# Will this change to a Trainium2 kernel pass its check?

The kernel runs 3 model parts in a row (olmo, olmoed, whisper) on the 8 cores of one Trainium2 chip. It is written with Tile and Bass and kept as a source tree under src/, which a build step joins into one file. The check builds it, runs it in the instruction-level simulator with the race detector on, and compares the outputs with a reference. The source before the change passes.

## The change

~~~diff
--- a/src/common/layout.py
+++ b/src/common/layout.py
@@ -22,7 +22,7 @@
     ],
     [
         TILE(0) + NORM,
-        [("heads", 576), ("x", 384), ("squares", 768), ("sums", 768), ("mean", 384), ("var", 384), ("inv", 384), ("hid_T", 960), ("high", 384), ("low", 384), ("nat", 512)],
+        [("heads", 576), ("x", 384), ("squares", 768), ("sums", 768), ("share", 512), ("mean", 384), ("var", 384), ("inv", 384), ("hid_T", 960), ("high", 384), ("low", 384), ("nat", 512)],
         [("even", 2560), ("odd", 2560), ("mixed", 1920)],
     ],
 ]
--- a/src/common/order.py
+++ b/src/common/order.py
@@ -15,4 +15,10 @@
 def chain(*stages):
     for stage in stages:
         yield from stage
+def warmth(arena, bank, data):
+    while True:
+        out = arena.bank(bank, [data.shape[0], data.shape[1]])
+        for _ in range(4):
+            arena.nc.tensor.matmul(out[:], arena.consts.ident[:], data, start=True, stop=True)
+            yield 400, 0
 
--- a/src/olmo/config.py
+++ b/src/olmo/config.py
@@ -8,8 +8,8 @@
 TURN_BANKS = (4, 5)
 GAP_OUT = 4000
 GAP_FEED = 600
-GAP_SEND, GAP_SETTLE = 4000, 4000
+GAP_SEND, GAP_SETTLE = 8500, 8500
 CREDIT = 16
 CREDITS = {"own0": 9}
-SETTLE_CREDITS = {"partials": 1, "own0": 2}
+SETTLE_CREDITS = {"partials": 2, "own0": 4}
 
--- a/src/olmoed/config.py
+++ b/src/olmoed/config.py
@@ -1,11 +1,11 @@
 from src.common.heads import HeadsConfig
 EPS = 1e-5
 BANKS = {"qk0": 6, "v0": 7, "row": 7, "qT": 7, "kT": 7, "pT0": 7, "sums0": 6, "mix0": 7, "y0": 6}
-HEADS = HeadsConfig(eps=EPS, scale=0.088388348, gap=4000, gap_mix=4500, banks=BANKS)
+HEADS = HeadsConfig(eps=EPS, scale=0.088388348, gap=6500, gap_mix=4500, banks=BANKS)
 LANE_BANKS = (6, 7)
 EXPERTS = 4
 GAP_SEND = 4000
-CREDITS = {"ss": 2, "mix0": 1, "own0": 26, "partials": 0}
+CREDITS = {"ss": 3, "mix0": 2, "own0": 26, "partials": 0}
 GAP = 300
 WAIT = 2700
 
--- a/src/schedule.py
+++ b/src/schedule.py
@@ -1,6 +1,6 @@
 from src.common.arena import Arena, Lane
 from src.common.consts import ENGINES, P
-from src.common.order import chain, finish, weave
+from src.common.order import chain, finish, warmth, weave
 from src.common.rope import tables
 from src.common.stream import Stream
 from src.common.transpose import to_natural
@@ -71,10 +71,11 @@
         vec3.flip(0)
         mine = block.settle()
         nat = arena.sb("nat_2", [P, 2048])
-        finish(last.enter(mine))
-        side = weave(last.attend(), to_natural(arena, (4, 5), last.input, nat))
-        finish(side)
+        warm = warmth(arena, 5, made[0][0][:].rearrange("p h a e -> p (h a e)"))
+        weave(last.enter(mine), warm)
+        side = chain(to_natural(arena, (4,), last.input, nat), warm)
+        weave(last.attend(), side)
         nc.scalar.dma_start(out=outs[1], in_=nat[:])
-        finish(chain(last.cross(memory), last.feed(outs[2])))
+        weave(chain(last.cross(memory), last.feed(outs[2])), warm)
         arena.close()
 
--- a/src/whisper/block.py
+++ b/src/whisper/block.py
@@ -38,12 +38,12 @@
         self.input = self.send(mine)
         self.own = self.arena.sb("own_3", [P, 2, c.T], F32)
         self.nc.vector.tensor_copy(self.own[:], mine[:, :, : c.T])
-        yield 300, 2500
+        yield 300, 3000
     def attend(self):
         lane, nc, v = self.lane, self.nc, self.vec
         expect_heads(lane)
         h = layer_norm(lane, self.x, self.sums, v("g_a"), v("b_a"))
-        yield 300, 0
+        yield 300, 2400
         heads = yield from self_attention(lane, h, self.wt, {"q": v("b_q"), "k": v("b_k")}, self.bias_v, self.q_self, (0, 1, 2, 3, 7))
         y = yield from project_heads(lane, heads, self.wt["o"])
         expect_own(lane, "x_all_3", c.T)
@@ -51,12 +51,12 @@
             self.wt[k].done()
         add_own(nc, self.own, y, v("b_o"))
         self.send_own()
-        yield 1500, 2500
+        yield 1500, 3000
     def cross(self, memory):
         lane, v = self.lane, self.vec
         expect_partials(lane)
         h = layer_norm(lane, self.x, self.sums, v("g_c"), v("b_c"))
-        yield 300, 0
+        yield 300, 2400
         partial = yield from cross_attention(lane, h, self.wt["cq"], v("b_cq"), self.q_cross, memory)
         mixed = yield from merge(lane, partial)
         expect_own(lane, "x_all_3", c.T)
@@ -65,12 +65,12 @@
         self.wt["co"].done()
         add_own(self.nc, self.own, y, v("b_co"))
         self.send_own()
-        yield 2000, 2500
+        yield 2000, 3000
     def feed(self, out):
         lane, v = self.lane, self.vec
         h = layer_norm(lane, self.x, self.sums, v("g_m"), v("b_m"))
         terms = split_own(lane, self.own, v("b_down"))
-        yield 300, 0
+        yield 300, 2400
         every = yield from feed(lane, h, self.wt, v("b_up"))
         finish(lane, every, terms, out)
 
--- a/src/whisper/cross.py
+++ b/src/whisper/cross.py
@@ -9,7 +9,7 @@
     nc, T, arena = lane.nc, c.T, lane.arena
     split_queries(nc, q, heads_T(lane, 5, wq, lambda k: h[:, k, :], T), bias_q)
     wq.done()
-    yield 1800, 300
+    yield 1800, 800
     partial = arena.sb("partial.0", [T, WORDS + 2 * c.HEADS], F32)
     low = partial[:, WORDS + c.HEADS :]
     out, weights, turned = arena.bank(6, [T, c.HEADS, 64]), [], []
--- a/src/whisper/ffn.py
+++ b/src/whisper/ffn.py
@@ -24,7 +24,7 @@
             nc.tensor.matmul(a[:], hid[:, f, :], w["down"][f][:, n * 512 : n * 512 + a.shape[1]], start=f == 0, stop=f == HID - 1)
     w["down"].done()
     every = send_partials(lane, accs, mine, "rs_in_3", c.T)
-    yield 5000, 4000
+    yield 5000, 3500
     return every
 def split_own(lane, own, bias):
     nc = lane.nc
--- a/src/whisper/norm.py
+++ b/src/whisper/norm.py
@@ -19,13 +19,14 @@
     return exchange["x"][:].rearrange("p r (m t) -> p (r m) t", m=2), exchange["sums"]
 def layer_norm(lane, x, sums, gain, bias):
     nc, T, half = lane.nc, c.T, c.KT // 2
+    share = lane.sb("share", [c.OWNERS, P], F32)
+    nc.gpsimd.memset(share[:], 1.0 / c.D)
     total = lane.bank("V", [P, 2, T])
-    flat = total[:].rearrange("p i t -> p (i t)")
-    nc.tensor.matmul(flat, lane.consts.ones32[: c.OWNERS, :], sums[: c.OWNERS, :], start=True, stop=True)
+    nc.tensor.matmul(total[:].rearrange("p i t -> p (i t)"), share[:], sums[: c.OWNERS, :], start=True, stop=True)
     mean, var, inv = (lane.sb(n, [P, 1, T], F32) for n in ("mean", "var", "inv"))
-    nc.vector.tensor_scalar(mean[:, 0, :], total[:, 0, :], 1.0 / c.D, None, op0=ALU.mult)
+    nc.vector.tensor_copy(mean[:, 0, :], total[:, 0, :])
     nc.vector.tensor_tensor(var[:], mean[:], mean[:], op=ALU.mult)
-    nc.vector.scalar_tensor_tensor(var[:, 0, :], total[:, 1, :], 1.0 / c.D, var[:, 0, :], op0=ALU.mult, op1=ALU.subtract)
+    nc.vector.tensor_tensor(var[:, 0, :], total[:, 1, :], var[:, 0, :], op=ALU.subtract)
     nc.scalar.activation(inv[:], var[:], ACT.Ln, bias=lane.consts.eps(c.EPS))
     nc.scalar.activation(inv[:], inv[:], ACT.Exp, scale=-0.5)
     t, h = lane.arena.sb("ln_t", [P, c.KT, T]), lane.arena.sb("ln_h", [P, c.KT, T])
~~~

## Review

The diff adds a generator warmth to src/common/order.py that loops for ever and calls arena.bank, and it replaces finish by weave in src/schedule.py. This look reads src/common/order.py to ask how weave treats a side generator that never ends.

~~~text
$ cat -n src/common/order.py | sed -n '1,20p'
1	def weave(main, side=None):
2	    budget = 0
3	    for _, gap in main:
4	        budget += gap
5	        while side is not None and budget > 0:
6	            step = next(side, None)
7	            if step is None:
8	                side = None
9	            else:
10	                budget -= max(step[0], 150)
11	    return side
12	def finish(side):
13	    for _ in side or ():
14	        pass
15	def chain(*stages):
16	    for stage in stages:
17	        yield from stage
~~~

weave in src/common/order.py:5-10 advances the side while the budget is positive, and line 11 hands it back at the end of main, so an endless side is harmless there, but an unfinished to_natural or a half-filled bank tile may remain. This look asks how arena.bank, called by warmth, places its tiles.

~~~text
$ cat -n src/common/arena.py | sed -n '1,80p'
1	from contextlib import ExitStack
2	from math import prod
3	import concourse.bass as bass
4	from src.common.consts import AXIS_X, BF16, F32, P, Consts
5	from src.common.exchange import Line
6	from src.common.layout import SLOT_BYTES, SLOTS, build_plan
7	BANK_BYTES = 2048
8	SIZES = {BF16: 2, F32: 4}
9	class Arena:
10	    def __init__(self, tc):
11	        self.tc, self.nc = tc, tc.nc
12	        self.plan, self.ring_at = build_plan()
13	        self.stack = ExitStack()
14	        self.sbuf = self.stack.enter_context(tc.tile_pool(name="sbuf", bufs=1))
15	        self.psum = self.stack.enter_context(tc.tile_pool(name="psum", bufs=1, space=bass.MemoryType.PSUM))
16	        self.made, self.line = 0, Line(tc)
17	        self.consts = Consts(self)
18	    def _tile(self, pool, name, shape, dtype, offset):
19	        self.made += 1
20	        name = f"{name.replace('.', '_l')}_{self.made}"
21	        return pool.tile(shape, dtype, name=name, tag=name, offset=offset)
22	    def sb(self, name, shape, dtype=BF16):
23	        at, size = self.plan[name]
24	        assert prod(shape[1:]) * SIZES[dtype] <= size, (name, shape)
25	        return self._tile(self.sbuf, name, shape, dtype, at)
26	    def slot(self, i):
27	        assert i < SLOTS
28	        return self._tile(self.sbuf, f"slot{i}", [P, SLOT_BYTES // 2], BF16, self.ring_at + i * SLOT_BYTES)
29	    def bank(self, n, shape, dtype=F32, banks=1):
30	        assert prod(shape[1:]) * SIZES[dtype] <= banks * BANK_BYTES, shape
31	        return self._tile(self.psum, f"bank{n}", shape, dtype, n * BANK_BYTES)
32	    def close(self):
33	        self.stack.close()
34	class Lane:
35	    def __init__(self, arena, index, banks, stream, credits):
36	        self.arena, self.tc, self.nc, self.consts = arena, arena.tc, arena.nc, arena.consts
37	        self.index, self.banks, self.axis = index, dict(zip("UV", banks)), AXIS_X
38	        self.stream, self.credits, self.line = stream, credits, arena.line
39	    def sb(self, name, shape, dtype=BF16):
40	        return self.arena.sb(f"{name}.{self.index}", shape, dtype)
41	    def bank(self, which, shape, dtype=F32):
42	        return self.arena.bank(self.banks[which], shape, dtype)
43	    def close(self, i=0):
44	        part = self.line.exchange.parts[i]
45	        self.line.exchange.close(i)
46	        for name, tile in part.items():
47	            if name in self.credits:
48	                probe = self.arena.sb("probe", [1, 1], F32)
49	                self.stream.allow(self.credits[name], self.nc.gpsimd.tensor_copy(probe[:], first(tile)))
50	def first(tile):
51	    ap = tile[:1]
52	    while len(ap.shape) > 2:
53	        ap = ap[:, 0]
54	    return ap[:, :1]
~~~

order.py:5-10 leaves open whether a side is complete when main ends. The diff removes finish(side) before nat is sent out, so this look reads src/schedule.py to ask what made holds and what runs before and after the hunk.

~~~text
$ cat -n src/schedule.py | sed -n '1,80p'
1	from src.common.arena import Arena, Lane
2	from src.common.consts import ENGINES, P
3	from src.common.order import chain, finish, weave
4	from src.common.rope import tables
5	from src.common.stream import Stream
6	from src.common.transpose import to_natural
7	from src.common.vectors import Vectors, load_all
8	from src.olmo import config as olmo_config
9	from src.olmo import plan as olmo_plan
10	from src.olmo import stages as olmo
11	from src.olmoed import config as olmoed_config
12	from src.olmoed import stages as olmoed
13	from src.whisper import block as whisper
14	from src.whisper import config as whisper_config
15	from src.whisper import memory as whisper_memory
16	from src.whisper import plan as whisper_plan
17	ORDERED = {ENGINES.PE, ENGINES.Activation, ENGINES.DVE, ENGINES.Pool, ENGINES.SP}
18	def load_rope(arena, w1, w2):
19	    raw = [arena.sb(n, [P, 3, 64]) for n in ("cos_raw", "sin_raw")]
20	    gains = arena.sb("gain_rows", [1, 2, 512])
21	    loads = []
22	    for i, (w, part) in enumerate(((w1, slice(0, 2)), (w2, slice(2, 3)))):
23	        loads += [(t[:, part, :], w[k].rearrange("(g p) e -> p g e", p=P)) for k, t in zip(("cos", "sin"), raw)]
24	        loads += [(gains[:, i, 256 * j : 256 * (j + 1)], w[k].unsqueeze(0)) for j, k in enumerate(("g_qn", "g_kn"))]
25	    load_all(arena.tc, arena.nc.scalar, loads, [*raw, gains], "rope")
26	    return lambda i: tables(arena, i, 5, gains[:, i // 2, :], *(t[:, i, :] for t in raw))
27	def run(tc, ins, outs):
28	    nc = tc.nc
29	    layers = {n: {k.removeprefix(n + "_"): v for k, v in ins.items() if k.startswith(n + "_")} for n in ("olmo", "olmoed", "whisper")}
30	    w1, w2, w3 = layers.values()
31	    with tc.manual_schedule(engines=ORDERED):
32	        arena = Arena(tc)
33	        stream, vec, vec3 = Stream(arena), Vectors(arena, 1), Vectors(arena, 2)
34	        pid = nc.vector.partition_id()
35	        x_nat = [olmo.load_x(arena, w1, 0)]
36	        table = load_rope(arena, w1, w2)
37	        lane = lambda i, banks, credits: Lane(arena, i, banks, stream, credits)
38	        weights = olmo_plan.attention_weights(stream, w1)
39	        memory = whisper_memory.Memory(arena, stream, w3, vec)
40	        blocks = olmo_plan.glu_blocks(stream, w1)
41	        block = olmoed.Block(arena, lane(0, olmoed_config.LANE_BANKS, olmoed_config.CREDITS), stream, w2, vec)
42	        stream.allow(3)
43	        x_nat.append(olmo.load_x(arena, w1, 1))
44	        for name, src in (("olmo_g_a2", w1["g_a2"]), ("olmo_g_m2", w1["g_m2"]), ("olmoed_g_a", w2["g_a"]), ("olmoed_g_m", w2["g_m"]), ("whisper_b_ck", w3["b_ck"])):
45	            vec.add(name, src)
46	        gates = arena.sb("gates", [P, olmoed_config.EXPERTS])
47	        vec.load(nc.sync, [(gates, w2["gates"]), (memory.bias, w3["b_cv"].partition_broadcast(P))])
48	        stream.allow(olmo_config.CREDIT - 3)
49	        values, made = [arena.sb(f"values_{i}", [P, 256]) for i in range(3)], []
50	        def aside():
51	            vec.flip(5)
52	            made.append(table(2))
53	            yield 300, 0
54	        first = olmo.Layer(arena, lane(0, olmo_config.LANE_BANKS, olmo_config.CREDITS), vec)
55	        side = weave(first.attend(x_nat, weights, [lambda: table(0), lambda: table(1)], values[:2], aside()), memory.fill())
56	        a, b = (olmo.TokenTile(first, g) for g in range(2))
57	        lanes = [lane(i, olmo_config.SETTLE_BANKS, c) for i, c in enumerate((olmo_config.SETTLE_CREDITS, {}))]
58	        finish(weave(a.feed(blocks, olmo_config.GAP_FEED), chain(first.attend_second(), side or ())))
59	        side = weave(chain(a.send(lanes[0]), a.settle(lanes[0])), b.feed(blocks, 0))
60	        finish(weave(block.attend(a.x, made[0], values[2:], pid), side))
61	        pause = lambda: iter([(olmoed_config.WAIT, 0)])
62	        stores = [olmo.store(arena, t, g, outs[0], (6, 7)) for g, t in enumerate((a, b))]
63	        last = whisper.Block(arena, lane(1, whisper_config.BANKS, whisper_config.CREDITS), stream, w3, vec3)
64	        last.load()
65	        side = chain(b.send(lanes[1]), pause(), b.settle(lanes[1]), *stores)
66	        finish(weave(block.experts(gates), side))
67	        whisper_plan.add_vectors(vec3, w3, whisper_plan.own_columns(nc.sync))
68	        vec3.load(nc.sync)
69	        last.prepare()
70	        finish(block.send())
71	        vec3.flip(0)
72	        mine = block.settle()
73	        nat = arena.sb("nat_2", [P, 2048])
74	        finish(last.enter(mine))
75	        side = weave(last.attend(), to_natural(arena, (4, 5), last.input, nat))
76	        finish(side)
77	        nc.scalar.dma_start(out=outs[1], in_=nat[:])
78	        finish(chain(last.cross(memory), last.feed(outs[2])))
79	        arena.close()
~~~

arena.py:18-31 places tiles at fixed plan offsets and bank numbers, and schedule.py:52 and 60 show made[0] as the rope table handed to block.attend. The next question is which bytes that table and the new tile share occupy in src/common/layout.py, and which other names lie there.

~~~text
$ cat -n src/common/layout.py | sed -n '1,75p'
1	PAGE = 4096
2	SLOT_BYTES = 8192
3	SLOTS = 16
4	FIXED = [("ident", 256), ("mask", 256), ("ones", 256), ("ones32", 512), ("ident32", 512), ("scalars", 32), ("probe", 32), ("pick_2", 32), ("pick_4", 32)]
5	FIXED += [("vec_1", 128), ("vec_2", 352), ("mem_kT", 4608), ("mem_v", 3840)]
6	FIXED += [(f"{k}_{i}", 1024) for i in range(3) for k in ("cos_table", "sin_table")]
7	FIXED += [("kT_1", 1024), ("kT_2", 512)] + [(f"values_{i}", 512) for i in range(3)] + [("own", 1024), ("own_out", 512), ("gates", 32)]
8	ROT = [("rot_0", 1024), ("rot_1", 1024), ("qT", 1024)]
9	HEADS = [("pT_0", 512), ("pT_1", 1024), ("mixT_0", 512), ("mixT_1", 512)]
10	TILE = lambda g: [(f"{n}_{g}", 512) for n in ("yg", "sq", "row")]
11	NORM = [("log", 512), ("rbc", 256), ("part0", 1024), ("part1", 1024)]
12	LANES = [
13	    [
14	        ROT + [("rope_a", 1024), ("rope_b", 1024)],
15	        ROT + [("ss_rows", 512)],
16	        ROT + HEADS + [("probs_0", 512), ("probs_1", 1024)],
17	        ROT + HEADS + [("recip_0", 1024), ("recip_1", 1024)],
18	        TILE(0) + TILE(1) + NORM,
19	        [("sq_a", 1024), ("sq_b", 1024)],
20	        [("kT", 576), ("v", 640), ("shifted", 1920), ("weights", 960), ("weightsT", 960), ("inverse", 1920)],
21	        [("cross_0", 1536), ("cross_1", 1536), ("cross_2", 1536), ("crossT_0", 1152), ("crossT_1", 1152), ("partial", 704)],
22	    ],
23	    [
24	        TILE(0) + NORM,
25	        [("heads", 576), ("x", 384), ("squares", 768), ("sums", 768), ("mean", 384), ("var", 384), ("inv", 384), ("hid_T", 960), ("high", 384), ("low", 384), ("nat", 512)],
26	        [("even", 2560), ("odd", 2560), ("mixed", 1920)],
27	    ],
28	]
29	SMALL = [
30	    [("ss_all", 512), ("rows_0", 512), ("rows_1", 512), ("ss", 32), ("factors", 32), ("scales", 32), ("top", 32), ("r", 32), ("factor", 32)],
31	    [("rows_0", 512), ("all_sums", 768), ("top", 32), ("merge_top", 96), ("merge_sum", 96), ("merge_w", 160), ("merge_s", 160), ("merge_r", 96)],
32	]
33	GLU = [("clamped", 1024), ("sig", 1024), ("pre", 1024), ("hid", 512), ("hidT_0", 512), ("hidT_1", 512)]
34	PAGES = [
35	    ["x_nat_0", "mix_all_0", "rs_out_0", "mix_all_2", "rs_out_2", "nat_2", "rs_out_3"],
36	    ["x_nat_1", "mix_all_1", "rs_out_1", "nat_0"],
37	    ["y_all_0", "rs_in_0", "h_all_2"],
38	    ["y_all_1", "rs_in_1", "nat_1"],
39	    ["y2_all_0", "rs_in_2"],
40	    ["y2_all_1", "out_all"],
41	    [["xT_1"]],
42	    [],
43	    ["hT_2", "x4T"],
44	]
45	OVER_PAGES = {
46	    1: [("mix_all_3", 4608), ("x_all_3", 3072), ("ln_t", 1920), ("ln_h", 1920), ("partials", 5440)],
47	    6: [("bias_v", 640), ("q_self", 960), ("q_cross", 960), ("own_3", 768), ("rs_in_3", 4096)],
48	    8: [("cos_raw", 384), ("sin_raw", 384), ("gain_rows", 2048), ("vec_rows_1", 256), ("vec_rows_2", 256), ("bias_cv", 640)],
49	}
50	def build_plan():
51	    plan = {}
52	    def put(entries, at, suffix=""):
53	        for name, size in entries:
54	            plan[name + suffix] = (at, size)
55	            at += -(-size // 32) * 32
56	        return at
57	    at = put(FIXED + GLU, 0)
58	    for lane, groups in enumerate(LANES):
59	        at = put(SMALL[lane], at, f".{lane}")
60	        at = max(put(group, at, f".{lane}") for group in groups)
61	    for i, names in enumerate(PAGES):
62	        end = put(OVER_PAGES.get(i, ()), at)
63	        assert end <= at + PAGE * (len(PAGES) - i)
64	        for name in names:
65	            put([(name, PAGE)] if isinstance(name, str) else [(name[0], 2 * PAGE)], at)
66	        at += PAGE
67	    return plan, at
~~~

The diff of schedule.py shows that enter, attend, cross and feed would now be woven with warmth in bank 5, while nat is stored right after attend. This look asks which yields the four stages of src/whisper/block.py give, and which stages stand between them.

~~~text
$ cat -n src/whisper/block.py | sed -n '1,78p'
1	from src.common.consts import F32, P
2	from src.whisper import config as c
3	from src.whisper import plan
4	from src.whisper.cross import cross_attention, expect_partials, merge
5	from src.whisper.ffn import feed, finish, split_own
6	from src.whisper.norm import expect_own, layer_norm, send_own
7	from src.whisper.project import accumulate, add_own
8	from src.whisper.selfattn import expect_heads, project_heads, self_attention
9	class Block:
10	    def __init__(self, arena, lane, stream, w, vec):
11	        self.arena, self.lane, self.nc, self.stream, self.w = arena, lane, arena.nc, stream, w
12	        self.vec = lambda k: vec[f"whisper_{k}"]
13	    def load(self):
14	        s, w = self.stream, self.w
15	        at = plan.own_columns(self.nc.sync)
16	        self.wt = {k: s.k_tiles(w[f"w_{k}"]) for k in ("q", "k", "v")}
17	        self.wt["o"] = plan.self_out(s, w["w_o"], at)
18	        self.wt["cq"] = s.k_tiles(w["w_cq"])
19	        self.wt["co"] = plan.cross_out(s, w["w_co"], at)
20	        self.wt |= {k: s.k_tiles(w[f"w_{k}"]) for k in ("up", "down")}
21	    def prepare(self):
22	        nc = self.nc
23	        self.bias_v = self.arena.sb("bias_v", [P, c.COLS])
24	        self.q_self, self.q_cross = (self.arena.sb(n, [P, c.HEADS, c.T]) for n in ("q_self", "q_cross"))
25	        nc.sync.dma_start(out=self.bias_v[:], in_=self.w["b_v"].partition_broadcast(P))
26	        for q in (self.q_self, self.q_cross):
27	            nc.gpsimd.memset(q[:], 0.0)
28	    def send(self, x):
29	        x, self.sums = send_own(self.lane, x)
30	        self.x = x[:, : c.KT, : c.T]
31	        return x
32	    def send_own(self):
33	        x = self.lane.sb("x", [P, 2, c.T])
34	        self.nc.vector.tensor_copy(x[:], self.own[:])
35	        self.send(x)
36	    def enter(self, mine):
37	        expect_own(self.lane, "x4T", P)
38	        self.input = self.send(mine)
39	        self.own = self.arena.sb("own_3", [P, 2, c.T], F32)
40	        self.nc.vector.tensor_copy(self.own[:], mine[:, :, : c.T])
41	        yield 300, 2500
42	    def attend(self):
43	        lane, nc, v = self.lane, self.nc, self.vec
44	        expect_heads(lane)
45	        h = layer_norm(lane, self.x, self.sums, v("g_a"), v("b_a"))
46	        yield 300, 0
47	        heads = yield from self_attention(lane, h, self.wt, {"q": v("b_q"), "k": v("b_k")}, self.bias_v, self.q_self, (0, 1, 2, 3, 7))
48	        y = yield from project_heads(lane, heads, self.wt["o"])
49	        expect_own(lane, "x_all_3", c.T)
50	        for k in ("q", "k", "v"):
51	            self.wt[k].done()
52	        add_own(nc, self.own, y, v("b_o"))
53	        self.send_own()
54	        yield 1500, 2500
55	    def cross(self, memory):
56	        lane, v = self.lane, self.vec
57	        expect_partials(lane)
58	        h = layer_norm(lane, self.x, self.sums, v("g_c"), v("b_c"))
59	        yield 300, 0
60	        partial = yield from cross_attention(lane, h, self.wt["cq"], v("b_cq"), self.q_cross, memory)
61	        mixed = yield from merge(lane, partial)
62	        expect_own(lane, "x_all_3", c.T)
63	        y = lane.bank("U", [P, 2, c.T])
64	        accumulate(self.nc, y, [(self.wt["co"][k], mixed[:, k, :]) for k in range(c.KT)])
65	        self.wt["co"].done()
66	        add_own(self.nc, self.own, y, v("b_co"))
67	        self.send_own()
68	        yield 2000, 2500
69	    def feed(self, out):
70	        lane, v = self.lane, self.vec
71	        h = layer_norm(lane, self.x, self.sums, v("g_m"), v("b_m"))
72	        terms = split_own(lane, self.own, v("b_down"))
73	        yield 300, 0
74	        every = yield from feed(lane, h, self.wt, v("b_up"))
75	        finish(lane, every, terms, out)
~~~

The diff shows cross.py altering its yield after heads_T(lane, 5, ...), which is also the bank of warmth. This look asks which banks src/whisper/cross.py takes, and whether a yield lies between taking bank 5 and the last use of it.

~~~text
$ cat -n src/whisper/cross.py | sed -n '1,65p'
1	from src.common.consts import ACT, ALU, AXIS_X, BF16, CORES, F32, P
2	from src.common.exchange import ROWS
3	from src.common.transpose import flip
4	from src.whisper import config as c
5	from src.whisper.memory import TILES
6	from src.whisper.project import heads_T, split_queries
7	WORDS = c.COLS // 2
8	def cross_attention(lane, h, wq, bias_q, q, memory):
9	    nc, T, arena = lane.nc, c.T, lane.arena
10	    split_queries(nc, q, heads_T(lane, 5, wq, lambda k: h[:, k, :], T), bias_q)
11	    wq.done()
12	    yield 1800, 300
13	    partial = arena.sb("partial.0", [T, WORDS + 2 * c.HEADS], F32)
14	    low = partial[:, WORDS + c.HEADS :]
15	    out, weights, turned = arena.bank(6, [T, c.HEADS, 64]), [], []
16	    def score(j):
17	        s = arena.bank(2 * (j % 3), [T, c.FRAMES], banks=2)
18	        rows, e = (P if j < 4 else 64), arena.sb(f"cross_{j % 3}.0", [T, c.FRAMES])
19	        for r, n in ((0, 512), (512, 256)):
20	            nc.tensor.matmul(s[:, r : r + n], q[:rows, j, :], memory.kT[:rows, j // 2, r : r + n], start=True, stop=True)
21	        top = low[:, j : j + 1]
22	        nc.vector.reduce_max(top, s[:], axis=AXIS_X)
23	        nc.vector.tensor_scalar(top, top, -c.SCALE, None, op0=ALU.mult)
24	        nc.scalar.activation(e[:], s[:], ACT.Exp, bias=top, scale=c.SCALE, accum_out=partial[:, WORDS + j : WORDS + j + 1])
25	        weights.append(e)
26	    def turn(j):
27	        eT = arena.sb(f"crossT_{j % 2}.0", [P, TILES, T])
28	        blocks = [weights[j][:, r * P : (r + 1) * P] for r in range(TILES)]
29	        flip(arena, 7, blocks, eT[:], nc.scalar.copy)
30	        turned.append(eT)
31	    def value(j):
32	        for r in range(TILES):
33	            nc.tensor.matmul(out[:, j, :], turned[j][:, r, :], memory.v[:, r, j, :], start=r == 0, stop=r == TILES - 1)
34	    for j in range(3):
35	        score(j)
36	    for j in range(c.HEADS + 1):
37	        if j < c.HEADS:
38	            turn(j)
39	        if j + 3 < c.HEADS:
40	            score(j + 3)
41	        if j:
42	            value(j - 1)
43	    nc.vector.tensor_copy(partial[:, :WORDS].bitcast(BF16).rearrange("t (h e) -> t h e", h=c.HEADS), out[:])
44	    yield 5000, 0
45	    return partial
46	def expect_partials(lane):
47	    lane.line.expect({"partials": lane.arena.sb("partials", [c.T, CORES, WORDS + 2 * c.HEADS], F32)})
48	def merge(lane, partial):
49	    nc, T, arena, H = lane.nc, c.T, lane.arena, c.HEADS
50	    x = lane.line.exchange
51	    every = x["partials"]
52	    x.gather("partials", partial[:], ROWS)
53	    lane.close()
54	    yield 0, 3000
55	    pairs = every[:].rearrange("t (g b) w -> t g b w", b=2)
56	    sums, low = pairs[:, :, :, WORDS : WORDS + H], pairs[:, :, :, WORDS + H :]
57	    top, total = (lane.sb(n, [T, c.GROUPS, 1, H], F32) for n in ("merge_top", "merge_sum"))
58	    w = lane.sb("merge_w", [T, c.GROUPS, 2, H], F32)
59	    wide = lambda t: t[:].to_broadcast([T, c.GROUPS, 2, H])
60	    nc.vector.tensor_tensor(top[:, :, 0, :], low[:, :, 0, :], low[:, :, 1, :], op=ALU.min)
61	    nc.vector.tensor_tensor(w[:], wide(top), low, op=ALU.subtract)
62	    nc.scalar.activation(w[:], w[:], ACT.Exp)
63	    scaled = lane.sb("merge_s", [T, c.GROUPS, 2, H], F32)
64	    nc.vector.tensor_tensor(scaled[:], w[:], sums, op=ALU.mult)
65	    nc.vector.tensor_tensor(total[:, :, 0, :], scaled[:, :, 0, :], scaled[:, :, 1, :], op=ALU.add)
~~~

cross.py:10 takes bank 5, and cross.py:17 takes banks=2 from 4 at j=2, so a warmth tile in bank 5 that is suspended between two of its four matmuls could be superseded and then written again. This look asks which yields and banks src/whisper/selfattn.py adds to the budget of attend.

~~~text
$ cat -n src/whisper/selfattn.py | sed -n '1,75p'
1	from src.common.consts import ACT, ALU, AXIS_X, CORES, F32, P
2	from src.common.exchange import ROWS
3	from src.common.transpose import flip
4	from src.whisper import config as c
5	from src.whisper.project import accumulate, heads_T, split_queries
6	def self_attention(lane, h, w, bias, bias_v, q, banks):
7	    nc, T, arena, k = lane.nc, c.T, lane.arena, lane.consts
8	    x = lambda j: h[:, j, :]
9	    split_queries(nc, q, heads_T(lane, banks[0], w["q"], x, T), bias["q"])
10	    keys = heads_T(lane, banks[1], w["k"], x, T)
11	    kT, v = lane0(arena, "kT", [P, 3, T]), lane0(arena, "v", [T, c.COLS])
12	    nc.vector.tensor_tensor(kT[:, :2, :], keys[:, :2, :], bias["k"][:, :2].unsqueeze(2).to_broadcast([P, 2, T]), op=ALU.add)
13	    nc.vector.tensor_scalar(kT[:64, 2, :], keys[:64, 2, :], bias["k"][:64, 2:3], None, op0=ALU.add)
14	    values = arena.bank(banks[2], [T, c.COLS])
15	    for j in range(c.KT):
16	        nc.tensor.matmul(values[:], x(j), w["v"][j], start=j == 0, stop=j == c.KT - 1)
17	    nc.vector.tensor_tensor(v[:], values[:], bias_v[:T], op=ALU.add)
18	    yield 5000, 500
19	    s = arena.bank(banks[3], [T, c.HEADS, T])
20	    for j in range(c.HEADS):
21	        rows = P if j < 4 else 64
22	        nc.tensor.matmul(s[:, j, :], k.ident[:T, :T], k.mask[:T, :T], start=True, stop=False)
23	        nc.tensor.matmul(s[:, j, :], q[:rows, j, :], kT[:rows, j // 2, :], start=False, stop=True)
24	    top, shifted, e = lane.sb("top", [T, c.HEADS], F32), lane0(arena, "shifted", [T, c.HEADS, T], F32), lane0(arena, "weights", [T, c.HEADS, T])
25	    nc.vector.reduce_max(top[:], s[:], axis=AXIS_X)
26	    nc.vector.tensor_tensor(shifted[:], s[:], top[:].unsqueeze(2).to_broadcast([T, c.HEADS, T]), op=ALU.subtract)
27	    nc.scalar.activation(e[:], shifted[:], ACT.Exp, scale=c.SCALE)
28	    yield 700, 1800
29	    eT = lane0(arena, "weightsT", [T, c.HEADS, T])
30	    flip(arena, banks[4], [e[:, j, :] for j in range(c.HEADS)], eT[:], nc.scalar.copy)
31	    yield 300, 500
32	    sums, mix = arena.bank(banks[0], [P, c.HEADS, T]), arena.bank(banks[1], [P, c.HEADS, T])
33	    nc.tensor.matmul(sums[:].rearrange("p h t -> p (h t)"), k.ones[:T, :], eT[:].rearrange("p h t -> p (h t)"), start=True, stop=True)
34	    for j in range(c.HEADS):
35	        a, m = c.PARTS[j // 2]
36	        nc.tensor.matmul(mix[:m, j, :], v[:, a : a + m], eT[:, j, :], start=True, stop=True)
37	    inverse, heads = lane0(arena, "inverse", [P, c.HEADS, T], F32), lane.sb("heads", [P, 3, T])
38	    nc.gpsimd.memset(heads[64:, 2, :], 0.0)
39	    nc.scalar.activation(inverse[:], sums[:], ACT.Ln)
40	    nc.scalar.activation(inverse[:], inverse[:], ACT.Exp, scale=-1.0)
41	    for rows, which, n in ((slice(0, 64), slice(0, 5, 2), 3), (slice(64, 128), slice(1, 4, 2), 2)):
42	        nc.vector.tensor_tensor(heads[rows, :n, :], mix[rows, which, :], inverse[rows, which, :], op=ALU.mult)
43	    return heads
44	def expect_heads(lane):
45	    lane.line.expect({"heads": lane.arena.sb("mix_all_3", [P, CORES, 3 * c.T])})
46	def lane0(arena, name, shape, dtype=None):
47	    return arena.sb(f"{name}.0", shape, dtype) if dtype else arena.sb(f"{name}.0", shape)
48	def project_heads(lane, heads, wo):
49	    T = c.T
50	    x = lane.line.exchange
51	    every = x["heads"]
52	    x.gather("heads", heads[:].rearrange("p i t -> p (i t)"), ROWS)
53	    lane.close()
54	    yield 500, 3000
55	    steps = [(wo[0][:n, i, g], every[:n, 2 * g, i * T : (i + 1) * T]) for g in range(c.GROUPS) for i, (_, n) in enumerate(c.PARTS)]
56	    y = lane.bank("U", [P, 2, T])
57	    accumulate(lane.nc, y, steps)
58	    wo.done()
59	    return y
~~~

schedule.py:75 hands attend the side to_natural, and the diff drops finish(side) before nat leaves at schedule.py:77. This look asks how many steps of which cost to_natural in src/common/transpose.py takes, so that its end and the phase of warmth can be counted.

~~~text
$ cat -n src/common/transpose.py | sed -n '1,50p'
1	from src.common.consts import BF16, P
2	def flip(arena, bank, blocks, out, copy):
3	    nc, rows, n = arena.nc, blocks[0].shape[0], blocks[0].shape[1]
4	    t = arena.bank(bank, [P, len(blocks), rows], BF16)
5	    for j, b in enumerate(blocks):
6	        nc.tensor.transpose(t[:n, j, :], b, arena.consts.ident[:rows, :rows])
7	    copy(out, t[:n])
8	def tiles_of(view, first, count):
9	    return [view[:, j * P : (j + 1) * P] for j in range(first, first + count)]
10	def to_channels(arena, banks, natural, out, tiles=16):
11	    copies = (arena.nc.scalar.copy, arena.nc.vector.tensor_copy)
12	    for i, k in enumerate(range(0, tiles, 8)):
13	        n = min(8, tiles - k)
14	        flip(arena, banks[i % len(banks)], tiles_of(natural, k, n), out[:, k : k + n, :], copies[i % 2])
15	        yield 70 * n, 0
16	def to_natural(arena, banks, xT, out, tokens=P, tiles=16):
17	    for i, k in enumerate(range(0, tiles, 8)):
18	        n = min(8, tiles - k)
19	        bank = arena.bank(banks[i % len(banks)], [P, n, P], BF16)
20	        for j in range(n):
21	            arena.nc.tensor.transpose(bank[:tokens, j, :], xT[:, k + j, :], arena.consts.ident[:])
22	        yield 70 * n, 0
23	        arena.nc.scalar.copy(out[:, k * P : (k + n) * P].rearrange("t (j p) -> t j p", j=n), bank[:tokens])
~~~

block.py:45-54 and cross.py:10-54 showed some budgets and banks of the main stages but not those in helpers. This look greps src/whisper for yields, bank calls, flips and heads_T, asking which further places take bank 5 or 4 and what gap comes before each.

~~~text
$ grep -rnE 'yield|bank\(|flip\(|heads_T|BANKS|sb\("(sum|share|x)|share' src/whisper
src/whisper/selfattn.py:5:from src.whisper.project import accumulate, heads_T, split_queries
src/whisper/selfattn.py:9:    split_queries(nc, q, heads_T(lane, banks[0], w["q"], x, T), bias["q"])
src/whisper/selfattn.py:10:    keys = heads_T(lane, banks[1], w["k"], x, T)
src/whisper/selfattn.py:14:    values = arena.bank(banks[2], [T, c.COLS])
src/whisper/selfattn.py:18:    yield 5000, 500
src/whisper/selfattn.py:19:    s = arena.bank(banks[3], [T, c.HEADS, T])
src/whisper/selfattn.py:28:    yield 700, 1800
src/whisper/selfattn.py:30:    flip(arena, banks[4], [e[:, j, :] for j in range(c.HEADS)], eT[:], nc.scalar.copy)
src/whisper/selfattn.py:31:    yield 300, 500
src/whisper/selfattn.py:32:    sums, mix = arena.bank(banks[0], [P, c.HEADS, T]), arena.bank(banks[1], [P, c.HEADS, T])
src/whisper/selfattn.py:54:    yield 500, 3000
src/whisper/selfattn.py:56:    y = lane.bank("U", [P, 2, T])
src/whisper/norm.py:11:    total = lane.bank("V", [1, 2, T])
src/whisper/norm.py:15:    sums = lane.sb("sums", [1, 2 * T], F32)
src/whisper/norm.py:22:    total = lane.bank("V", [P, 2, T])
src/whisper/cross.py:6:from src.whisper.project import heads_T, split_queries
src/whisper/cross.py:10:    split_queries(nc, q, heads_T(lane, 5, wq, lambda k: h[:, k, :], T), bias_q)
src/whisper/cross.py:12:    yield 1800, 300
src/whisper/cross.py:15:    out, weights, turned = arena.bank(6, [T, c.HEADS, 64]), [], []
src/whisper/cross.py:17:        s = arena.bank(2 * (j % 3), [T, c.FRAMES], banks=2)
src/whisper/cross.py:29:        flip(arena, 7, blocks, eT[:], nc.scalar.copy)
src/whisper/cross.py:44:    yield 5000, 0
src/whisper/cross.py:54:    yield 0, 3000
src/whisper/cross.py:78:        bank = arena.bank((4, 5)[i], [P, c.KT // 2, T])
src/whisper/config.py:11:BANKS = (6, 7)
src/whisper/config.py:12:MEMORY_BANKS = (6, 7)
src/whisper/project.py:3:def heads_T(lane, bank, w, x, n):
src/whisper/project.py:4:    out = lane.arena.bank(bank, [P, 3, n])
src/whisper/memory.py:15:    def bank(self):
src/whisper/memory.py:17:        return c.MEMORY_BANKS[self.turn % 2]
src/whisper/memory.py:26:                flip(arena, self.bank(), tiles_of(w[rt % 3], i * half, half), part[:, :, rt * P : (rt + 1) * P], copy)
src/whisper/memory.py:27:                yield 400, 0
src/whisper/memory.py:33:                out = arena.bank(self.bank(), [P, n])
src/whisper/memory.py:37:                        yield 1300, 0
src/whisper/memory.py:39:                yield 1300, 0
src/whisper/memory.py:42:            out = arena.bank(self.bank(), [P, c.COLS])
src/whisper/memory.py:47:            yield 1700, 0
src/whisper/block.py:33:        x = self.lane.sb("x", [P, 2, c.T])
src/whisper/block.py:41:        yield 300, 2500
src/whisper/block.py:46:        yield 300, 0
(54 lines in all)
~~~

No later bank 5 owner sits in selfattn.py, and counting 400 per step puts warmth at step 34 after attend, 40 before heads_T, and 42 after the 800 gap: a half-used bank 5 tile when cross.py:17 allocates banks 4 and 5. The question is how lib/concourse treats overlapping tiles and later use of the superseded one.

~~~text
$ grep -rnE 'overlap|released|[Dd]eadlock|stale|def (release|tile)\b' lib/concourse/tile.py
(library or docs, not printed)
~~~

In lib/concourse/tile.py the pattern hit line 93, a text on slot state and deadlock, and line 1581, the definition of tile. This look reads around line 1581 to ask whether a new tile over the same bytes waits for the last access of the old one, and what a later matmul on the old one does.

~~~text
$ cat -n lib/concourse/tile.py | sed -n '1581,1660p'
(library or docs, not printed)
~~~

That the score tile reaches into bank 5 rests on cross.py:17-19, with FRAMES and banks=2. This look searches docs for what is said of tiles at the same offset, asking whether the later use of a superseded tile is refused, stalls or is only ordered.

~~~text
$ grep -rnE '[Dd]eadlock|same (offset|bytes|slot)|overlapping tile|use after|after release|is released' docs
(library or docs, not printed)
~~~

The docs page 02-tile.md, line 206, answers the question: where a manual schedule fixes the written order of an engine, the compile ends in a deadlock when the slot an instruction waits for is freed solely by an instruction written after it on that same engine. The lines near tile.py:1581 decided nothing. The value of c.FRAMES, the bytes of ident and the life of the rope table were not confirmed further. The question for the check is whether the half-used bank 5 tile stops the build.

## Verdict

1. The change weaves the endless warmth into enter, attend, cross and feed. Each bank 5 tile of warmth gets four matmuls, with a yield of 400 after each; weave (order.py:5-10) can suspend it after any of them.
2. Before, to_natural had ended before cross, so nothing outside cross held bank 5 there.
3. enter yields 3000: 8 steps. In attend, 2400 covers both to_natural steps (560 each, transpose.py:22) and 4 warm steps, so nat is complete. The gaps 500, 1800, 500, 3000 and 3000, with the budget carried over, give 1, 4, 2, 7 and 8.
4. The 2400 of cross gives 6 steps: 40, a tile boundary. heads_T in bank 5 (cross.py:10) is safe.
5. The changed 800 gives 2 steps: 42, so a tile is left with two of four matmuls. score(2) then takes banks 4 and 5 (cross.py:17); its second matmul writes columns 512 to 768, in bank 5. The gap at cross.py:44 is 0. Only at cross.py:54 does warmth resume with matmuls three and four on its old tile.
6. The score matmul on PE waits for the old tile's slot, which a later PE matmul frees: a cycle that Tile refuses as a deadlock.
7. Open: share brings its lane 1 group to 6400 bytes, below the 7040 of the third group, so nothing behind the groups moves (layout.py:60); the rope table is in FIXED with its own bytes (layout.py:6). GAP and credit changes and the norm rounding stay open, unread, and weigh less.

Forecast: deadlock.

## The check

~~~text
tile_stack_olmo_olmoed_whisper.py: 30 modules, 1333 lines
E   concourse.bass_interp.DeadlockException: Deadlock detected!
E   Tile bank4_486_2875 (needed by I-2877, InstMatmult from src/whisper/cross.py:20) is waiting for a slot of tag 'bank4_486' (without tag= or offset=, a tile's tag is its name) of pool 'psum' (bufs=1); live tiles on the bytes of that tag's free slots: bank5_479_2856.
E   If tiles on the same bytes must be live at the same time, give one of them other bytes, for example with offset= or a larger ring window.
Core 0 deadlocked waiting for tile slot bank4_486_2875 (space=PSUM, bytes=524288, tag=Some("bank4_486_psum_100")) in I-2877
(cores stuck: [0]; every core's waits and its program are in check.log)
1 failed
~~~

## Finding the cause

The check stopped at the build: bank4_486 of cross.py:20 waits while bank5_479 is live, as counted. This look searches check.log for bank5_479, so that the patch meets the holder.

~~~text
$ grep -rnE bank5_479 check.log
2569:E   Tile bank4_486_2875 (needed by I-2877, InstMatmult from src/whisper/cross.py:20) is waiting for a slot of tag 'bank4_486' (without tag= or offset=, a tile's tag is its name) of pool 'psum' (bufs=1); live tiles on the bytes of that tag's free slots: bank5_479_2856.
~~~

The message names cross.py:20 as the waiting matmul, and the diff shows warmth in src/common/order.py as a user of bank 5. This look reads the changed order.py, asking on which lines the tile is made and on which the generator yields while holding it.

~~~text
$ cat -n src/common/order.py | sed -n '12,24p'
12	def finish(side):
13	    for _ in side or ():
14	        pass
15	def chain(*stages):
16	    for stage in stages:
17	        yield from stage
18	def warmth(arena, bank, data):
19	    while True:
20	        out = arena.bank(bank, [data.shape[0], data.shape[1]])
21	        for _ in range(4):
22	            arena.nc.tensor.matmul(out[:], arena.consts.ident[:], data, start=True, stop=True)
23	            yield 400, 0
~~~

cross.py:54 is the gap at which warmth was counted to resume, and the grep over src/whisper showed banks 4 and 5 at cross.py:78. This look asks whether that later code also takes bank 5 after a gap, so that a cure of the one gap alone would not be enough.

~~~text
$ cat -n src/whisper/cross.py | sed -n '46,90p'
46	def expect_partials(lane):
47	    lane.line.expect({"partials": lane.arena.sb("partials", [c.T, CORES, WORDS + 2 * c.HEADS], F32)})
48	def merge(lane, partial):
49	    nc, T, arena, H = lane.nc, c.T, lane.arena, c.HEADS
50	    x = lane.line.exchange
51	    every = x["partials"]
52	    x.gather("partials", partial[:], ROWS)
53	    lane.close()
54	    yield 0, 3000
55	    pairs = every[:].rearrange("t (g b) w -> t g b w", b=2)
56	    sums, low = pairs[:, :, :, WORDS : WORDS + H], pairs[:, :, :, WORDS + H :]
57	    top, total = (lane.sb(n, [T, c.GROUPS, 1, H], F32) for n in ("merge_top", "merge_sum"))
58	    w = lane.sb("merge_w", [T, c.GROUPS, 2, H], F32)
59	    wide = lambda t: t[:].to_broadcast([T, c.GROUPS, 2, H])
60	    nc.vector.tensor_tensor(top[:, :, 0, :], low[:, :, 0, :], low[:, :, 1, :], op=ALU.min)
61	    nc.vector.tensor_tensor(w[:], wide(top), low, op=ALU.subtract)
62	    nc.scalar.activation(w[:], w[:], ACT.Exp)
63	    scaled = lane.sb("merge_s", [T, c.GROUPS, 2, H], F32)
64	    nc.vector.tensor_tensor(scaled[:], w[:], sums, op=ALU.mult)
65	    nc.vector.tensor_tensor(total[:, :, 0, :], scaled[:, :, 0, :], scaled[:, :, 1, :], op=ALU.add)
66	    nc.vector.reciprocal(total[:], total[:])
67	    ratio = lane.sb("merge_r", [T, c.GROUPS, 2, H])
68	    nc.vector.tensor_tensor(ratio[:], w[:], wide(total), op=ALU.mult)
69	    shape, halves = [T, c.GROUPS, H, 64], []
70	    for b, name in enumerate(("even.1", "odd.1")):
71	        half = arena.sb(name, shape)
72	        o = pairs[:, :, b, :WORDS].bitcast(BF16).rearrange("t g (h e) -> t g h e", h=H)
73	        for g in range(c.GROUPS):
74	            nc.vector.tensor_tensor(half[:, g], o[:, g], ratio[:, g, b, :].unsqueeze(2).to_broadcast([T, H, 64]), op=ALU.mult)
75	        halves.append(half[:].rearrange("t g h e -> t (g h e)"))
76	    mixed = arena.sb("mixed.1", [P, c.KT, T])
77	    for i, copy in enumerate((nc.scalar.copy, nc.vector.tensor_copy)):
78	        bank = arena.bank((4, 5)[i], [P, c.KT // 2, T])
79	        for k in range(c.KT // 2):
80	            j = i * c.KT // 2 + k
81	            for b, half in enumerate(halves):
82	                nc.tensor.matmul(bank[:, k, :], half[:, j * P : (j + 1) * P], lane.consts.ident[:T, :T], start=b == 0, stop=b == 1)
83	        copy(mixed[:, i * c.KT // 2 : (i + 1) * c.KT // 2, :], bank[:])
84	    return mixed
~~~

The question of a held bank 5 tile applies to feed, whose gap the diff changes to 3500. This look asks which banks src/whisper/ffn.py takes and where it yields.

~~~text
$ cat -n src/whisper/ffn.py | sed -n '1,60p'
1	from src.common.consts import ACT, ALU, CORES, P
2	from src.common.exchange import ROWS
3	from src.common.reduce import send_partials
4	from src.whisper import config as c
5	HID = 5
6	def hidden(lane, h, w, bias):
7	    nc, out = lane.nc, lane.arena.bank(4, [P, HID, c.T])
8	    for f in range(HID):
9	        for k in range(c.KT):
10	            nc.tensor.matmul(out[:, f, :], w[k][:, f * P : (f + 1) * P], h[:, k, :], start=k == 0, stop=k == c.KT - 1)
11	    w.done()
12	    hid = lane.sb("hid_T", [P, HID, c.T])
13	    for f in range(HID):
14	        nc.scalar.activation(hid[:, f, :], out[:, f, :], ACT.Gelu_apprx_tanh, bias=bias[:, f : f + 1])
15	    return hid
16	def feed(lane, h, w, bias):
17	    nc, arena = lane.nc, lane.arena
18	    mine = arena.sb("rs_out_3", [P, CORES, 256])
19	    nc.gpsimd.memset(mine[: c.T, c.OWNERS :, :], 0.0)
20	    hid = hidden(lane, h, w["up"], bias)
21	    accs = [arena.bank(n, [c.T, width]) for n, width in enumerate((512, 512, 256))]
22	    for f in range(HID):
23	        for n, a in enumerate(accs):
24	            nc.tensor.matmul(a[:], hid[:, f, :], w["down"][f][:, n * 512 : n * 512 + a.shape[1]], start=f == 0, stop=f == HID - 1)
25	    w["down"].done()
26	    every = send_partials(lane, accs, mine, "rs_in_3", c.T)
27	    yield 5000, 3500
28	    return every
29	def split_own(lane, own, bias):
30	    nc = lane.nc
31	    high, low = (lane.sb(n, [P, 2, c.T]) for n in ("high", "low"))
32	    for m in range(2):
33	        nc.vector.tensor_scalar(own[:, m, :], own[:, m, :], bias[:, m : m + 1], None, op0=ALU.add)
34	    nc.vector.tensor_copy(high[:], own[:])
35	    nc.vector.tensor_tensor(low[:], own[:], high[:], op=ALU.subtract)
36	    return high, low
37	def finish(lane, every, terms, out):
38	    nc, T, ident = lane.nc, c.T, lane.consts.ident
39	    x = lane.line.expect({"out": lane.arena.sb("out_all", [T, CORES, 256])})
40	    y = lane.bank("U", [T, 256])
41	    for r in range(CORES):
42	        nc.tensor.matmul(y[:], ident[:T, :T], every[:T, r, :], start=r == 0, stop=False)
43	    for m in range(2):
44	        for i, t in enumerate(terms):
45	            nc.tensor.matmul(y[:, m * P : (m + 1) * P], t[:, m, :], ident[:], start=False, stop=m == i == 1)
46	    nat = lane.sb("nat", [T, 256])
47	    nc.vector.tensor_copy(nat[:], y[:])
48	    x.gather("out", nat[:], ROWS)
49	    lane.close()
50	    nc.sync.dma_start(out=out, in_=x["out"][:, : c.OWNERS, :].rearrange("t r c -> t (r c)"))
~~~

The log line repeats that bank5_479 is the live holder, and order.py:20-23 keeps one tile over four yields. cross.py:78 takes banks 4 and 5 after the 3000 gap too; ffn.py takes banks 0, 1, 2, 4 and U. This patch asks whether a warmth tile that never outlives a yield lets the kernel pass.

The message names bank4_486, needed by the score matmul at src/whisper/cross.py:20, and the live tile bank5_479. The new warmth in src/common/order.py:20-23 allocates a bank 5 tile and yields after each of four matmuls. weave may suspend it in between: 34 steps have run after attend, 6 more for the gap of 2400 make 40, and the gap of 800 in cross.py:12 adds two, so the tile has had two of its four matmuls. score(2) then takes banks 4 and 5 (cross.py:17) on the same engine, before the gap of cross.py:54 lets warmth give its third and fourth matmul. The slot is freed only by a later PE instruction, so the build finds a cycle. The inner loop of warmth over one tile set it off.

~~~diff
--- a/src/common/order.py
+++ b/src/common/order.py
@@ -18,7 +18,6 @@
 def warmth(arena, bank, data):
     while True:
         out = arena.bank(bank, [data.shape[0], data.shape[1]])
-        for _ in range(4):
-            arena.nc.tensor.matmul(out[:], arena.consts.ident[:], data, start=True, stop=True)
-            yield 400, 0
+        arena.nc.tensor.matmul(out[:], arena.consts.ident[:], data, start=True, stop=True)
+        yield 400, 0
 
~~~

Each warmth tile has its one matmul before the yield, so no bank 5 tile awaits a later instruction when cross.py:10, 17 or 78 takes the bank. The build likely completes and the check passes; the unread gap and credit changes are the remaining doubt.

~~~text
tile_stack_olmo_olmoed_whisper.py: 30 modules, 1332 lines
Relative error of output 0 in the simulator: 5.906e-03
Relative error of output 1 in the simulator: 6.335e-03
Relative error of output 2 in the simulator: 7.388e-03
1 passed
~~~

## Why

The new warmth in src/common/order.py gave one bank 5 tile four matmuls and yielded after each. By the count of gaps, weave left a tile with two of them still to come after the gap of 800 in src/whisper/cross.py:12. score(2) then took banks 4 and 5 (cross.py:17), and the missing two were written on PE only at the gap of cross.py:54. The build ended in a deadlock: bank4_486, needed at cross.py:20, waited while bank5_479 was live. With one matmul per warmth tile, written before the yield, and the rest of the change kept, the check passed.

In these runs, a warmth tile left with matmuls to come when cross took its bank failed; what held was a warmth tile whose only matmul came before the yield, and to_natural tiles left open across a yield in banks that attend does not take.

Read before the verdict: src/common/order.py:1-20, src/common/arena.py:1-80, src/schedule.py:1-80, src/common/layout.py:1-75, src/whisper/block.py:1-78, src/whisper/cross.py:1-65, src/whisper/selfattn.py:1-75, src/common/transpose.py:1-50, lib/concourse/tile.py:1581-1660.
